# Will this change to a Trainium2 kernel pass its check?

The kernel runs 3 model parts in a row (whispe, codegen350, persimmon) on the 8 cores of one Trainium2 chip. It is written with Tile and Bass and kept as a source tree under src/, which a build step joins into one file. The check builds it, runs it in the instruction-level simulator with the race detector on, and compares the outputs with a reference. The source before the change passes.

## The change

~~~diff
--- a/src/persimmon/down.py
+++ b/src/persimmon/down.py
@@ -1,15 +1,16 @@
 from src.common.finish import send_partial
 from src.persimmon.config import FIRST_COLUMN, TILES
 BANKS = (4, 6, 0, 2)
-def run(k):
+TURNS = [(j, half) for half in range(2) for j in range(TILES)]
+def run(k, turns):
     jobs = []
-    for turn in range(2 * TILES):
-        j, half = divmod(turn, 2)
+    for turn in turns:
+        j, half = TURNS[turn]
         cols = slice(1024 * half, 1024 * (half + 1))
         pairs = [(k["p.hid"][:, m, :], k[f"p.wdn{m // 2}"][:, m % 2, cols]) for m in range(8)]
         jobs.append((BANKS[turn], pairs, j, k.take(f"p.part{turn}")))
     k.pipeline.run("p_down", [k["p.hid"], *(k[f"p.wdn{i}"] for i in range(4))], jobs)
-    for turn in range(2 * TILES):
+    for turn in turns:
         at = FIRST_COLUMN + 1024 * turn
         send_partial(k, k["e.got"][:, at : at + 1024], k[f"p.part{turn}"][:])
 
--- a/src/persimmon/finish.py
+++ b/src/persimmon/finish.py
@@ -4,13 +4,12 @@
 from src.persimmon.config import FIRST, FIRST_COLUMN, ROWS, TILES
 def load(k, group):
     row(k, "p.bdn", k.ins["persimmon_b_down"], group)
-def run(k):
-    y = k.take("p.y")
-    for half in range(2):
-        cols, pair = slice(1024 * half, 1024 * (half + 1)), k.banks.pair("p_sum", 4 + 2 * half)
-        parts = [(FIRST + i, partial(k, "e.got", FIRST_COLUMN + 2048 * i + 1024 * half, 1024)) for i in range(TILES)]
-        reduce_rows(k, pair, parts, ROWS, "p.bdn", (k["c.y"],), cols.start)
-        copy_rows(k, y[:, cols], pair, ROWS)
-        collect(k, k[f"e.p{half}"], y[ROWS, cols])
-        store(k, k[f"e.p{half}"], k.outs[2][:, cols], 0, TILES)
+def run(k, half):
+    y = k.live.get("p.y") or k.take("p.y")
+    cols, pair = slice(1024 * half, 1024 * (half + 1)), k.banks.pair("p_sum", 4 + 2 * half)
+    parts = [(FIRST + i, partial(k, "e.got", FIRST_COLUMN + 1024 * (TILES * half + i), 1024)) for i in range(TILES)]
+    reduce_rows(k, pair, parts, ROWS, "p.bdn", (k["c.y"],), cols.start)
+    copy_rows(k, y[:, cols], pair, ROWS)
+    collect(k, k[f"e.p{half}"], y[ROWS, cols])
+    store(k, k[f"e.p{half}"], k.outs[2][:, cols], 0, TILES)
 
--- a/src/schedule.py
+++ b/src/schedule.py
@@ -64,6 +64,7 @@
     w_attend.run(k)
     k.consts.selectors()
     c_rotary.tables(k)
+    p_norm.widen(k)
     w_out.prepare(k)
     fold = p_fold.Fold(k, 6)
     fold.step(4)
@@ -77,12 +78,11 @@
     w_out.measure(k, w.TRAIL)
     w_up.start(k, w.LEAD, "e.h0", 2, 2).run()
     k.take("p.scaled")
-    p_norm.widen(k)
-    fold_weights(k, range(2))
     w_out.send(k, w.TRAIL, 2, "e.h1", "w.hl1")
     w_out.keep(k, w.TRAIL)
     k.stream.run_behind(p_plan.DOWN_LOADS[:2], k["w.arrived0"])
     w_down.run(k, LEAD, (0, 2, 4, 0))
+    fold_weights(k, range(2))
     for j in LEAD:
         w_down.send(k, j)
     trail = w_up.start(k, w.TRAIL, "e.h1", 2, 4)
@@ -106,6 +106,7 @@
     for j in TRAIL:
         w_down.send(k, j, k["c.arrived"])
     w_hand.to_rank0(k, w.LEAD)
+    w_hand.to_output(k, w.LEAD, LEAD)
     lead, trail = c_up.start(k, c.LEAD, 0), c_up.start(k, c.TRAIL, 2)
     lead.step(4)
     c_qkv.turns(k, 3, lambda: lead.step(10))
@@ -138,10 +139,11 @@
     c_hand.total(k, c.TRAIL, C_TRAIL, 6)
     c_hand.store(k, c.TRAIL)
     c_hand.to_rank0(k, c.TRAIL)
-    w_hand.to_output(k, w.LEAD, LEAD, k["p.arrived"])
     w_hand.to_output(k, w.TRAIL, TRAIL, k["p.arrived"])
     c_hand.to_output(k, c.LEAD, C_LEAD, k["p.arrived"])
     c_hand.to_output(k, c.TRAIL, C_TRAIL)
-    p_down.run(k)
-    p_finish.run(k)
+    p_down.run(k, range(3))
+    p_finish.run(k, 0)
+    p_down.run(k, range(3, 4))
+    p_finish.run(k, 1)
 
~~~

## Review

The change splits p_down and p_finish into two parts, moves p_norm.widen and fold_weights, and moves w_hand.to_output of the lead rows without its k["p.arrived"] argument. Which order of stages does src/schedule.py show?

~~~text
$ cat -n src/schedule.py | sed -n '1,80p'
1	from src.codegen350 import attend as c_attend
2	from src.codegen350 import config as c
3	from src.codegen350 import down as c_down
4	from src.codegen350 import ffn_up as c_up
5	from src.codegen350 import hand_over as c_hand
6	from src.codegen350 import norm_in as c_norm
7	from src.codegen350 import plan as c_plan
8	from src.codegen350 import qkv as c_qkv
9	from src.codegen350 import rotary as c_rotary
10	from src.common import landing
11	from src.common.norms import EXP_SET
12	from src.common.transpose import warm
13	from src.persimmon import down as p_down
14	from src.persimmon import ffn_up as p_up
15	from src.persimmon import finish as p_finish
16	from src.persimmon import fold as p_fold
17	from src.persimmon import norm_in as p_norm
18	from src.persimmon import plan as p_plan
19	from src.whispe import attend as w_attend
20	from src.whispe import config as w
21	from src.whispe import ffn_down as w_down
22	from src.whispe import ffn_up as w_up
23	from src.whispe import hand_over as w_hand
24	from src.whispe import norm_in as w_norm
25	from src.whispe import out_proj as w_out
26	from src.whispe import plan as w_plan
27	from src.whispe import qkv as w_qkv
28	STAGES = (
29	    "start", "w.norm", "w.qkv", "w.attend", "w.out", "w.up", "w.down", "w.hand", "c.norm", "w.late", "c.qkv", 
30	    "c.attend", "c.up", "c.down", "w.last", "c.hand", "p.norm", "c.late", "p.up", "p.down", "p.finish", "end",
31	)
32	LEAD, TRAIL = range(4), range(4, 6)
33	C_LEAD, C_TRAIL = range(2, 4), range(2)
34	def shards():
35	    return {**w_plan.SHARDS, **c_plan.SHARDS, **p_plan.SHARDS}
36	def buffers(tables):
37	    weights = [*w_plan.WEIGHTS, *c_plan.WEIGHTS, *p_plan.WEIGHTS]
38	    return [*tables, *landing.BUFFERS, *weights, *w_plan.WORK, *c_plan.WORK, *p_plan.WORK]
39	def load(k):
40	    group = []
41	    w_norm.load(k)
42	    for one in (w_qkv.load, w_out.load, w_hand.load, c_norm.load, c_hand.load, p_finish.load):
43	        one(k, group)
44	    k.nc.scalar.preload_act_table_set(EXP_SET)
45	    k.stream.run(w_plan.LOADS[:3])
46	    k.stream.small(k.nc.sync, group)
47	    k.stream.run(w_plan.LOADS[3:] + c_plan.LOADS)
48	    for one in (w_up.load, c_up.load, p_up.load):
49	        one(k)
50	    w_attend.prepare(k)
51	    k.take_rows("w.xl", w.MINE)
52	    k.consts.late()
53	def fold_weights(k, blocks):
54	    for fb in blocks:
55	        p_fold.weights(k, fb)
56	def nothing():
57	    pass
58	def run(k):
59	    w_norm.run(k, w_qkv.Projections(k).step)
60	    k.stream.run(p_plan.UP_LOADS)
61	    k.local_rows(k["w.xl"], k.ins["whispe_x"], w.TILES)
62	    c_rotary.load(k)
63	    p_norm.load(k)
64	    w_attend.run(k)
65	    k.consts.selectors()
66	    c_rotary.tables(k)
67	    w_out.prepare(k)
68	    fold = p_fold.Fold(k, 6)
69	    fold.step(4)
70	    w_out.project(k, w.LEAD, 2)
71	    fold.step(10)
72	    w_out.measure(k, w.LEAD)
73	    w_out.send(k, w.LEAD, 4, "e.h0", "w.hl0")
74	    w_out.keep(k, w.LEAD)
75	    w_out.project(k, w.TRAIL, 0)
76	    fold.step(10)
77	    w_out.measure(k, w.TRAIL)
78	    w_up.start(k, w.LEAD, "e.h0", 2, 2).run()
79	    k.take("p.scaled")
80	    p_norm.widen(k)
~~~

Which files does the source tree hold, so that the hand, placement and pool files can be found?

~~~text
$ wc -l src/*
    1 src/NAME
  206 src/build.py
   30 src/codegen350/attend.py
    7 src/codegen350/config.py
    7 src/codegen350/down.py
   12 src/codegen350/ffn_up.py
   15 src/codegen350/hand_over.py
   13 src/codegen350/norm_in.py
   42 src/codegen350/plan.py
   31 src/codegen350/qkv.py
   28 src/codegen350/rotary.py
   42 src/common/arena.py
   85 src/common/attention.py
   13 src/common/banks.py
   40 src/common/consts.py
   21 src/common/exchange.py
   41 src/common/ffn.py
   28 src/common/finish.py
   30 src/common/kit.py
   25 src/common/landing.py
   47 src/common/norms.py
    4 src/common/order.py
   26 src/common/params.py
   33 src/common/pipeline.py
   37 src/common/stream.py
   18 src/common/transpose.py
   11 src/common/types.py
   33 src/main.py
    7 src/persimmon/config.py
   14 src/persimmon/down.py
   24 src/persimmon/ffn_up.py
   15 src/persimmon/finish.py
   37 src/persimmon/fold.py
   17 src/persimmon/norm_in.py
   28 src/persimmon/plan.py
  146 src/schedule.py
   53 src/whispe/attend.py
    6 src/whispe/config.py
    6 src/whispe/ffn_down.py
   17 src/whispe/ffn_up.py
   16 src/whispe/hand_over.py
   49 src/whispe/norm_in.py
   34 src/whispe/out_proj.py
   43 src/whispe/plan.py
   37 src/whispe/qkv.py
 1475 total
~~~

STAGES in src/schedule.py ends in p.down, p.finish and end. What does Persimmon's plan place, with which lifetimes, for p.scaled, p.y and p.part?

~~~text
$ cat -n src/persimmon/plan.py | sed -n '1,28p'
1	from src.common.arena import Buffer
2	from src.common.stream import Load, whole
3	from src.common.types import AXES, BF16, F32
4	SHARDS = {"persimmon_w_up": (None, AXES), "persimmon_b_up": (AXES,), "persimmon_w_down": (AXES, None)}
5	WEIGHTS = [
6	    *(Buffer(f"p.wup{i}", (128, 4, 1024), BF16, "w.qkv", "p.up") for i in range(4)),
7	    *(Buffer(f"p.wdn{i}", (128, 2, 2048), BF16, ("w.up", "c.qkv")[i // 2], "p.down") for i in range(4)),
8	]
9	WORK = [
10	    Buffer("p.z", (64, 1024), BF16, "p.norm", "p.norm"),
11	    Buffer("p.zl", (128, 8, 32), BF16, "p.norm", "p.up"),
12	    Buffer("p.row", (1, 1024), F32, "c.qkv", "c.qkv"),
13	    Buffer("p.scaled", (128, 2, 1024), BF16, "w.up", "c.norm"),
14	    Buffer("p.relu", (128, 2, 256), F32, "p.up", "p.up"),
15	    Buffer("p.hid", (128, 8, 256), BF16, "p.up", "p.down"),
16	    *(Buffer(f"p.part{i}", (128, 1024), BF16, "p.down", "p.finish") for i in range(4)),
17	    Buffer("p.y", (64, 2048), BF16, "p.finish", "p.finish"),
18	]
19	def _up(i):
20	    half, first = i // 2, 4 * (i % 2)
21	    def source(ins):
22	        rows = ins["persimmon_w_up"].rearrange("(h p k) n -> h p k n", h=2, k=8)
23	        return rows[half][:, first : first + 4, :]
24	    return Load(f"p.wup{i}", whole, source)
25	def _down(i):
26	    return Load(f"p.wdn{i}", whole, lambda ins: ins["persimmon_w_down"].rearrange("(m p) n -> p m n", p=128)[:, 2 * i : 2 * i + 2, :])
27	UP_LOADS = [_up(i) for i in range(4)]
28	DOWN_LOADS = [_down(i) for i in range(4)]
~~~

What do copy_rows and store do with engines and queues?

~~~text
$ cat -n src/common/finish.py | sed -n '1,28p'
1	from src.common.banks import WIDE
2	from src.common.order import behind
3	from src.common.params import add_row
4	from src.common.types import SLICE
5	ROW = 2048
6	def send_partial(k, got, part, after=None):
7	    k.exchange.scatter(got, part, "R (S t) c -> S (R t) c", after)
8	def reduce_rows(k, pair, parts, rows, bias, residuals, at=0):
9	    nc, sel = k.nc, k.consts.select
10	    for n, ps in enumerate(pair):
11	        wide, out = slice(512 * n, 512 * (n + 1)), ps[rows, 0, :]
12	        add_row(k, out, bias, slice(at + wide.start, at + wide.stop), start=True, stop=False)
13	        for one in residuals:
14	            nc.tensor.matmul(out, lhsT=k.consts.ident[:, rows], rhs=one[:, wide], start=False, stop=False)
15	        for i, (j, got) in enumerate(parts):
16	            nc.tensor.matmul(out, lhsT=sel[:, j, rows], rhs=got[:, wide], start=False, stop=i == len(parts) - 1)
17	def collect(k, box, rows):
18	    k.exchange.gather(box[:, :, :], rows, "R p c -> S R p c")
19	def copy_rows(k, out, pair, rows):
20	    k.nc.vector.tensor_copy(out=out[rows, :WIDE], in_=pair[0][rows, 0, :])
21	    k.nc.scalar.copy(out=out[rows, WIDE:], in_=pair[1][rows, 0, :])
22	def store(k, box, out, first, tiles, after=None):
23	    view = out.rearrange("(j r t) c -> j t r c", r=8, t=SLICE)
24	    for i in range(tiles):
25	        rows = box[:, i * SLICE : (i + 1) * SLICE, :].rearrange("r t c -> t r c")
26	        dma = k.nc.sync.dma_start(out=view[first + i], in_=rows, max_dma_last_dim=ROW)
27	        if after is not None:
28	            behind(k, dma, after, "keeps the queues free for an exchange")
~~~

How does src/common/arena.py place tiles?

~~~text
$ cat -n src/common/arena.py | sed -n '1,42p'
1	from dataclasses import dataclass
2	from concourse import mybir
3	ALIGN = 64
4	LIMIT = 190 * 1024
5	@dataclass(frozen=True)
6	class Buffer:
7	    name: str
8	    shape: tuple
9	    dtype: object
10	    born: str
11	    dies: str
12	    @property
13	    def size(self):
14	        n = 4 if self.dtype == mybir.dt.float32 else 2
15	        for d in self.shape[1:]:
16	            n *= d
17	        return -(-n // ALIGN) * ALIGN
18	def pack(buffers, stages):
19	    at = {s: i for i, s in enumerate(stages)}
20	    placed, where = [], {}
21	    for b in buffers:
22	        lo, hi = at[b.born], at[b.dies]
23	        assert lo <= hi, f"{b.name} dies before it is born"
24	        busy = sorted((o, o + s) for o, s, l, h in placed if l <= hi and lo <= h)
25	        spot = 0
26	        for start, end in busy:
27	            if start - spot >= b.size:
28	                break
29	            spot = max(spot, end)
30	        assert spot + b.size <= LIMIT, f"{b.name}: no room at {spot} for {b.size} bytes"
31	        assert b.name not in where, f"{b.name} is listed twice"
32	        placed.append((spot, b.size, lo, hi))
33	        where[b.name] = spot
34	    return where
35	class Arena:
36	    def __init__(self, pool, buffers, stages):
37	        self.pool = pool
38	        self.buffers = {b.name: b for b in buffers}
39	        self.where = pack(buffers, stages)
40	    def take(self, name):
41	        b = self.buffers[name]
42	        return self.pool.tile(list(b.shape), b.dtype, offset=self.where[name], name=name.replace(".", "_"))
~~~

src/persimmon/plan.py, lines 7, 15 and 17, shows p.wdn0 to 3 and p.hid dying in p.down and p.y born in p.finish, so p.y taken before the last product may lie on one. p.scaled lives w.up to c.norm. Which sizes and lifetimes does the Whispe plan place first?

~~~text
$ cat -n src/whispe/plan.py | sed -n '1,43p'
1	from src.common.arena import Buffer
2	from src.common.stream import Load, blocked, tall, whole
3	from src.common.types import AXES, BF16
4	SHARDS = {
5	    "whispe_w_q": (None, AXES), "whispe_w_k": (None, AXES), "whispe_w_v": (None, AXES),
6	    "whispe_b_q": (AXES,), "whispe_b_k": (AXES,), "whispe_b_v": (AXES,),
7	    "whispe_w_up": (None, AXES), "whispe_b_up": (AXES,), "whispe_w_down": (AXES, None),
8	}
9	WEIGHTS = [
10	    Buffer("w.wq", (128, 8, 128), BF16, "start", "w.qkv"),
11	    Buffer("w.wk", (128, 8, 128), BF16, "start", "w.qkv"),
12	    Buffer("w.wv", (128, 8, 128), BF16, "start", "w.attend"),
13	    Buffer("w.wo", (128, 8, 1024), BF16, "start", "w.out"),
14	    Buffer("w.wup", (128, 8, 512), BF16, "start", "w.late"),
15	    Buffer("w.wdn", (128, 4, 1024), BF16, "start", "w.late"),
16	]
17	WORK = [
18	    Buffer("w.x", (128, 6, 1024), BF16, "start", "w.norm"),
19	    Buffer("w.xl", (128, 1024), BF16, "start", "w.out"),
20	    Buffer("w.junk", (128, 1024), BF16, "start", "w.norm"),
21	    Buffer("w.h", (128, 8, 768), BF16, "w.norm", "w.attend"),
22	    Buffer("w.q", (128, 2, 768), BF16, "start", "w.attend"),
23	    Buffer("w.k", (128, 2, 768), BF16, "start", "w.attend"),
24	    Buffer("w.v", (128, 2, 6, 128), BF16, "start", "w.attend"),
25	    Buffer("w.p", (128, 2, 2, 6, 256), BF16, "w.attend", "w.attend"),
26	    Buffer("w.mix", (128, 768), BF16, "w.attend", "w.out"),
27	    Buffer("w.hi", (128, 1024), BF16, "w.out", "w.last"),
28	    Buffer("w.lo", (128, 1024), BF16, "w.out", "w.last"),
29	    Buffer("w.z", (96, 1024), BF16, "w.out", "w.out"),
30	    Buffer("w.hl0", (128, 8, 64), BF16, "w.out", "w.late"),
31	    Buffer("w.hl1", (128, 8, 32), BF16, "w.out", "w.late"),
32	    Buffer("w.hid", (128, 4, 768), BF16, "w.up", "w.late"),
33	    *(Buffer(f"w.part{j}", (128, 1024), BF16, "w.down", "w.late") for j in range(6)),
34	    Buffer("w.y", (128, 1024), BF16, "w.hand", "c.late"),
35	]
36	LOADS = [
37	    Load("w.wk", whole, blocked("whispe_w_k")),
38	    Load("w.wq", whole, blocked("whispe_w_q")),
39	    Load("w.wv", whole, blocked("whispe_w_v")),
40	    Load("w.wo", whole, tall("whispe_w_o")),
41	    Load("w.wup", whole, blocked("whispe_w_up")),
42	    Load("w.wdn", whole, tall("whispe_w_down")),
43	]
~~~

Which buffers does the Codegen plan place between the Whispe and Persimmon lists?

~~~text
$ cat -n src/codegen350/plan.py | sed -n '1,42p'
1	from src.common.arena import Buffer
2	from src.common.stream import Load, blocked, tall, whole
3	from src.common.types import AXES, BF16
4	SHARDS = {
5	    "codegen350_w_q": (None, AXES), "codegen350_w_k": (None, AXES), "codegen350_w_v": (None, AXES),
6	    "codegen350_w_o": (AXES, None), "codegen350_w_up": (None, AXES), "codegen350_b_up": (AXES,),
7	    "codegen350_w_down": (AXES, None),
8	}
9	WEIGHTS = [
10	    Buffer("c.wq", (128, 8, 128), BF16, "start", "c.qkv"),
11	    Buffer("c.wk", (128, 8, 128), BF16, "start", "c.qkv"),
12	    Buffer("c.wv", (128, 8, 128), BF16, "start", "c.qkv"),
13	    Buffer("c.wo", (128, 1024), BF16, "start", "c.late"),
14	    Buffer("c.wup", (128, 8, 512), BF16, "start", "c.late"),
15	    Buffer("c.wdn", (128, 4, 1024), BF16, "start", "c.late"),
16	    Buffer("c.cos", (128, 512), BF16, "start", "c.qkv"),
17	    Buffer("c.sin", (128, 512), BF16, "start", "c.qkv"),
18	]
19	WORK = [
20	    Buffer("c.angle", (128, 2, 4, 16), BF16, "start", "w.attend"),
21	    Buffer("c.wide", (128, 2, 4, 128), BF16, "w.attend", "w.attend"),
22	    Buffer("c.z", (64, 1024), BF16, "c.norm", "c.norm"),
23	    Buffer("c.hl", (128, 8, 64), BF16, "c.norm", "c.attend"),
24	    Buffer("c.raw", (128, 3, 512), BF16, "c.qkv", "c.qkv"),
25	    Buffer("c.turn", (128, 4, 512), BF16, "c.qkv", "c.qkv"),
26	    Buffer("c.q", (128, 2, 512), BF16, "w.late", "c.late"),
27	    Buffer("c.k", (128, 2, 512), BF16, "w.late", "c.late"),
28	    Buffer("c.v", (128, 2, 4, 128), BF16, "w.late", "c.late"),
29	    Buffer("c.p", (128, 2, 2, 4, 256), BF16, "c.attend", "c.late"),
30	    *(Buffer(f"c.mix{i}", (128, 256), BF16, "c.attend", "c.late") for i in range(2)),
31	    *(Buffer(f"c.hid{i}", (128, 4, 256), BF16, "c.attend", "c.late") for i in range(2)),
32	    *(Buffer(f"c.part{j}", (128, 1024), BF16, "c.down", "c.late") for j in range(4)),
33	    Buffer("c.y", (128, 1024), BF16, "w.late", "p.finish"),
34	]
35	LOADS = [
36	    Load("c.wq", whole, blocked("codegen350_w_q")),
37	    Load("c.wk", whole, blocked("codegen350_w_k")),
38	    Load("c.wv", whole, blocked("codegen350_w_v")),
39	    Load("c.wup", whole, blocked("codegen350_w_up")),
40	    Load("c.wo", whole, lambda ins: ins["codegen350_w_o"][:, :]),
41	    Load("c.wdn", whole, tall("codegen350_w_down")),
42	]
~~~

Which tables come first in the arena, and how are the pools and the exchange opened in src/main.py?

~~~text
$ cat -n src/main.py | sed -n '1,33p'
1	from concourse import mybir
2	from src import schedule
3	from src.common import landing
4	from src.common.arena import Arena, Buffer
5	from src.common.banks import Banks
6	from src.common.consts import Consts
7	from src.common.exchange import Exchange, open_exchange
8	from src.common.kit import Kit
9	from src.common.params import ROWS_SHAPE
10	from src.common.pipeline import Pipeline
11	from src.common.stream import Stream
12	from src.common.types import BF16
13	ORDERED = {mybir.EngineType.PE, mybir.EngineType.Activation, mybir.EngineType.DVE, mybir.EngineType.Pool}
14	TABLES = [
15	    Buffer("k.ident", (128, 128), BF16, "start", "end"),
16	    Buffer("k.select", (128, 6, 96), BF16, "start", "end"),
17	    Buffer("k.swap", (128, 128), BF16, "start", "end"),
18	    Buffer("k.mask_q", (128, 128), BF16, "start", "end"),
19	    Buffer("k.mask_k", (128, 128), BF16, "start", "end"),
20	    Buffer("k.ones", (128, 512), BF16, "start", "end"),
21	    Buffer("k.rows", ROWS_SHAPE, BF16, "start", "end"),
22	]
23	def input_shard_spec():
24	    return schedule.shards()
25	def tile_stack_whispe_codegen350_persimmon_kernel(tc, ins, outs):
26	    with tc.sbuf_pool(name="arena", bufs=1) as sbuf, tc.sbuf_pool(name="small", bufs=2) as small, tc.psum_pool(name="banks", bufs=1) as psum:
27	        k = Kit(tc, tc.nc, ins, outs, Arena(sbuf, schedule.buffers(TABLES), schedule.STAGES), Banks(psum), small)
28	        k.stream, k.pipeline = Stream(k), Pipeline(k)
29	        with open_exchange(tc, landing.allocate(k), landing.SENDS) as handle, tc.manual_schedule(engines=ORDERED):
30	            k.exchange = Exchange(k, handle)
31	            k.consts = Consts(k)
32	            schedule.load(k)
33	            schedule.run(k)
~~~

How does src/common/pipeline.py order jobs, banks and copies, given that it now runs twice for p_down?

~~~text
$ cat -n src/common/pipeline.py | sed -n '1,33p'
1	from src.common.types import PARTS
2	RING = 3
3	class Pipeline:
4	    def __init__(self, kit):
5	        self.kit, self.count = kit, 0
6	        names = ("full", "dve", "act")
7	        self.sets = [[kit.tc.alloc_semaphore(f"pipe{i}_{x}") for x in names] for i in range(RING)]
8	    def run(self, name, operands, jobs):
9	        k, nc = self.kit, self.kit.nc
10	        full, dve, act = self.sets[self.count % RING]
11	        self.count += 1
12	        done, pairs_at, last_use = {(full, 2 * len(jobs)): operands}, {}, {}
13	        with k.tc.tile_critical(name=name, done=done):
14	            for turn, (bank, pairs, j, out) in enumerate(jobs):
15	                pair = pairs_at.get(bank) or k.banks.pair(name, bank)
16	                pairs_at[bank] = pair
17	                done[(dve, turn + 1)], done[(act, turn + 1)] = [pair[0], out], [pair[1], out]
18	                for n, ps in enumerate(pair):
19	                    if bank in last_use:
20	                        nc.tensor.wait_ge((dve, act)[n], last_use[bank])
21	                    self.fill(ps[:, 0, :], pairs, j, n).then_inc(full, 1)
22	                nc.vector.wait_ge(full, 2 * turn + 1)
23	                nc.vector.tensor_copy(out=out[:, :512], in_=pair[0][:, 0, :]).then_inc(dve, 1)
24	                nc.scalar.wait_ge(full, 2 * turn + 2)
25	                nc.scalar.copy(out=out[:, 512:], in_=pair[1][:, 0, :]).then_inc(act, 1)
26	                last_use[bank] = turn + 1
27	    def fill(self, ps, pairs, j, n):
28	        for i, (left, right) in enumerate(pairs):
29	            mm = self.kit.nc.tensor.matmul(
30	                ps, lhsT=left[:, PARTS * j : PARTS * (j + 1)], rhs=right[:, 512 * n : 512 * (n + 1)],
31	                start=i == 0, stop=i == len(pairs) - 1,
32	            )
33	        return mm
~~~

Packing those lists puts p.y, 4096 bytes alive only in p.finish, at offset 0 of the band above the tables and landing buffers, where p.wdn0 (8192 bytes, to p.down) lies; the second p_down reads p.wdn0 after p.y is taken. Other hazards: the ring of three sets of pipe semaphores, bank reuse, queue order. What do the docs say of overlapping pool tiles, release and tile_critical?

~~~text
$ grep -rnE 'overlap|release|tile_critical|offset=' docs
(library or docs, not printed)
~~~

The docs search pointed to docs/trainium-docs/programming-models/02-tile.md line 48 on tile offsets: where tiles placed with offset= overlap, the first write to one is held until each tile already written there has been used for the last time. How is a critical section treated as one unit, and with which waits on its listed tensors?

~~~text
$ cat -n docs/trainium-docs/programming-models/02-tile.md | sed -n '116,180p'
(library or docs, not printed)
~~~

How does a manual schedule fix the order of the engines around a section, and which cycle stops it?

~~~text
$ cat -n docs/trainium-docs/programming-models/02-tile.md | sed -n '182,215p'
(library or docs, not printed)
~~~

Lines 48, 153 and 206 of 02-tile.md leave one question: a p.y copy written earlier on DVE and Activation waits for p.wdn0, freed by a later section with copies on the same engines. Also open is the early e.w0 store, w_hand.to_output of the lead rows without its k["p.arrived"] argument. Does the build stop on the slot cycle between p.y and p.wdn0?

## Verdict

1. The change runs p_down turns 0 to 2, p_finish half 0, p_down turn 3, then p_finish half 1. It also moves widen, two folds and the e.w0 store.
2. Memory: persimmon/plan.py lines 7 and 17 give p.wdn0 to p.down and p.y to p.finish. First fit (arena.py lines 18 to 34) puts both at the lowest offset above the tables and landing buffers: p.wdn0 8192 bytes, p.y 4096.
3. Before, each p_down read of p.wdn0 preceded p.y. Now half 0 writes p.y on DVE and Activation (finish.py lines 20 and 21), while turn 3, written later, still reads p.wdn0 for m 0 and 1.
4. The Tile page makes the first write of p.y wait for the last use of p.wdn0, which is the second section. That section has copies on DVE and Activation (pipeline.py lines 23 and 25), and manual_schedule keeps both engines in written order. The section likely counts as one unit, so copy and section wait on each other: the build likely stops. This weighs most.
5. Columns: send and partial both use 2048 + 1024 * turn, with turn = 2 * half + i. They match.
6. Banks: p_sum uses pairs 4 and 6, turn 3 pair 2. They are disjoint.
7. Pipe semaphores: each Pipeline.run takes the next of three sets (pipeline.py lines 10 and 11), so the two p_down sections, which follow each other, use different sets.
8. p.scaled is still taken before folding, and widen precedes it. Closed by program order.
9. Open: queue effect of the early e.w0 store without p.arrived; likely only timing.

Forecast: deadlock.

## The check

~~~text
tile_stack_whispe_codegen350_persimmon.py: 43 modules, 1315 lines
E   concourse.bass_interp.DeadlockException: Deadlock detected!
E   Tile p_y_1883 (needed by I-1894, InstTensorCopy from src/common/finish.py:20) is waiting for a slot of tag 'offset=33408 bytes=4096 bufs=1 align_bytes=32' of pool 'arena' (bufs=1); live tiles on the bytes of that tag's free slots: p_wdn0_994.
E   If tiles on the same bytes must be live at the same time, give one of them other bytes, for example with offset= or a larger ring window.
Core 0 deadlocked waiting for tile slot p_y_1883 (space=SB, bytes=524288, tag=Some("offset=33408 bytes=4096 bufs=1 align_bytes=32_arena_95")) in I-1894
Core 0 deadlocked waiting for tile slot p_y_1883 (space=SB, bytes=524288, tag=Some("offset=33408 bytes=4096 bufs=1 align_bytes=32_arena_95")) in I-1895
(cores stuck: [0]; every core's waits and its program are in check.log)
1 failed
~~~

## Finding the cause

The check answered that the build stops: p_y waits for the slot held by p_wdn0 at offset 33408. Does giving p.y a lifetime from p.down on place it on bytes free in both stages, and does the split order then pass?

Tile's scheduler names p_y_1883, needed by the copy at src/common/finish.py line 20, waiting at offset 33408 for bytes held by p_wdn0_994. src/persimmon/plan.py line 17 gives p.y the single stage p.finish, while line 7 keeps p.wdn0 to p.down, so first fit in src/common/arena.py places both at 33408. The change in src/schedule.py runs p_finish.run(k, 0) before p_down.run(k, range(3, 4)). The copies of half 0 into p.y are then written before the section of turn 3, whose matmuls still read p.wdn0 and which has copies on the same DVE and Activation engines. The copy waits for the section's release of p.wdn0, and the section waits for its written place behind the copy. The declared stages no longer describe the order.

~~~diff
--- a/src/persimmon/plan.py
+++ b/src/persimmon/plan.py
@@ -14,7 +14,7 @@
     Buffer("p.relu", (128, 2, 256), F32, "p.up", "p.up"),
     Buffer("p.hid", (128, 8, 256), BF16, "p.up", "p.down"),
     *(Buffer(f"p.part{i}", (128, 1024), BF16, "p.down", "p.finish") for i in range(4)),
-    Buffer("p.y", (64, 2048), BF16, "p.finish", "p.finish"),
+    Buffer("p.y", (64, 2048), BF16, "p.down", "p.finish"),
 ]
 def _up(i):
     half, first = i // 2, 4 * (i % 2)
~~~

First fit gives p.y 4096 bytes beyond p.wdn0 to p.wdn3, p.hid and the four p.part tiles, on bytes of Codegen weights that die in c.late. The slot cycle should go, the build should complete, and the kernel likely passes; the early e.w0 store stays the least examined part.

~~~text
tile_stack_whispe_codegen350_persimmon.py: 43 modules, 1315 lines
Relative error of output 0 in the simulator: 3.464e-03
Relative error of output 1 in the simulator: 4.918e-03
Relative error of output 2 in the simulator: 5.756e-03
1 passed
~~~

## Why

The change wrote p_finish.run(k, 0) ahead of p_down.run(k, range(3, 4)), while src/persimmon/plan.py still gave p.y only the stage p.finish and p.wdn0 a life to p.down. First fit put both at offset 33408. Half 0's DVE and Activation copies into p.y thus came before turn 3's section, which multiplies by p.wdn0 and has copies on both ordered engines. Tile's scheduler stopped the build with p_y waiting for p_wdn0's slot. Starting p.y in p.down, the one edit made, let the changed kernel pass. No run separately tests whether the section was placed as one unit. Here, shared bytes held while the last p_down turn was written before p.y's first copy; with that copy written earlier, shared bytes failed and p.y's life begun in p.down passed.

Read before the verdict: src/schedule.py:1-80, src/persimmon/plan.py:1-28, src/common/finish.py:1-28, src/common/arena.py:1-42, src/whispe/plan.py:1-43, src/codegen350/plan.py:1-42, src/main.py:1-33, src/common/pipeline.py:1-33, docs/trainium-docs/programming-models/02-tile.md:116-180, docs/trainium-docs/programming-models/02-tile.md:182-215.
